# Will this change to a Trainium2 kernel pass its check?

The kernel runs 3 model parts in a row (whispe, codegen350, persimmon) on the 8 cores of one Trainium2 chip. It is written with Tile and Bass and kept as a source tree under src/, which a build step joins into one file. The check builds it, runs it in the instruction-level simulator with the race detector on, and compares the outputs with a reference. The source before the change passes.

## The change

~~~diff
--- a/src/schedule/start1.py
+++ b/src/schedule/start1.py
@@ -17,14 +17,14 @@
     n1.dve_moments(k, 0)
     n1.dve_moments(k, 1)
     n1.dve_scale(k, 0)
+    n1.dve_moments(k, 2)
     consts.dve_columns(k)
+    n1.dve_moments(k, 3)
+    n1.lift(k, 1)
     fold.dve(k)
-    n1.lift(k, 1)
-    for m in (2, 3):
-        n1.dve_moments(k, m)
     n1.dve_moments(k, 4)
+    n1.lift(k, 3)
     n1.dve_moments(k, 5)
-    n1.lift(k, 3)
     n1.dve_scale(k, 5)
     q1.dve_values(k, 0)
     n1.lift(k, 5)
@@ -36,9 +36,9 @@
     consts.act_early(k)
     n1.act_scale(k, 1)
     n1.lift(k, 0)
-    fold.act(k)
     n1.act_scale(k, 2)
     n1.act_scale(k, 3)
+    fold.act(k)
     n1.lift(k, 2)
     n1.act_scale(k, 4)
     q1.act_evacuate(k, 0)
@@ -54,14 +54,15 @@
     consts.pe_columns(k)
     warm.pe(k, 3, 2)
     n1.pe_turn(k, 1)
-    warm.pe(k, 4, 2)
+    warm.pe(k, 2, 2)
     fold.pe(k)
+    n1.pe_turn(k, 2)
+    warm.pe(k, 2, 2)
+    n1.pe_turn(k, 3)
     q1.pe(k, 0)
-    n1.pe_turn(k, 2)
-    n1.pe_turn(k, 3)
+    n1.pe_turn(k, 4)
+    q1.pe(k, 1)
     q1.pe_values(k, 0)
-    q1.pe(k, 1)
-    n1.pe_turn(k, 4)
     n1.pe_turn(k, 5)
     q1.pe_values(k, 1)
     q1.pe(k, 2)
--- a/src/whispe/attention.py
+++ b/src/whispe/attention.py
@@ -56,10 +56,9 @@
             sm.act_exp(k, C, b, a)
             if b and a == 3:
                 sm.lift(k, C, 0)
-    sm.lift(k, C, 1)
-    sm.lift(k, C, 2)
+    for n in (1, 2, 3):
+        sm.lift(k, C, n)
     sm.act_rows(k, C, 2)
-    sm.lift(k, C, 3)
     for a in range(6):
         sm.act_exp(k, C, 2, a)
 def act_lift(k, n):
~~~

## Review

The change reorders the vector, activation and tensor engine sequences in src/schedule/start1.py and the lifts in src/whispe/attention.py. What does the full order of src/schedule/start1.py say for each engine before the change?

~~~text
$ cat -n src/schedule/start1.py | sed -n '1,80p'
1	from src.common import consts
2	from src.common import exchange
3	from src.common import warm
4	from src.whispe import attention as a1
5	from src.whispe import fold
6	from src.whispe import norm_in as n1
7	from src.whispe import qkv as q1
8	def pool(k):
9	    consts.pool_ident(k)
10	    consts.pool_fill(k)
11	    exchange.hello(k)
12	    for m in range(6):
13	        n1.pool_rstd(k, m)
14	    consts.pool_shape(k)
15	def dve(k):
16	    q1.dve_pads(k)
17	    n1.dve_moments(k, 0)
18	    n1.dve_moments(k, 1)
19	    n1.dve_scale(k, 0)
20	    consts.dve_columns(k)
21	    fold.dve(k)
22	    n1.lift(k, 1)
23	    for m in (2, 3):
24	        n1.dve_moments(k, m)
25	    n1.dve_moments(k, 4)
26	    n1.dve_moments(k, 5)
27	    n1.lift(k, 3)
28	    n1.dve_scale(k, 5)
29	    q1.dve_values(k, 0)
30	    n1.lift(k, 5)
31	    q1.dve_values(k, 1)
32	    consts.dve_sel(k)
33	    q1.dve_values(k, 2)
34	    a1.dve_blocks(k)
35	def act(k):
36	    consts.act_early(k)
37	    n1.act_scale(k, 1)
38	    n1.lift(k, 0)
39	    fold.act(k)
40	    n1.act_scale(k, 2)
41	    n1.act_scale(k, 3)
42	    n1.lift(k, 2)
43	    n1.act_scale(k, 4)
44	    q1.act_evacuate(k, 0)
45	    n1.lift(k, 4)
46	    q1.act_evacuate(k, 1)
47	    q1.act_evacuate(k, 2)
48	    a1.act_blocks(k)
49	def pe(k):
50	    k.pe.wait_ge(k.s["c_pool"], 12)
51	    warm.pe(k, 12, 2)
52	    n1.pe_turn(k, 0)
53	    warm.pe(k, 4, 2)
54	    consts.pe_columns(k)
55	    warm.pe(k, 3, 2)
56	    n1.pe_turn(k, 1)
57	    warm.pe(k, 4, 2)
58	    fold.pe(k)
59	    q1.pe(k, 0)
60	    n1.pe_turn(k, 2)
61	    n1.pe_turn(k, 3)
62	    q1.pe_values(k, 0)
63	    q1.pe(k, 1)
64	    n1.pe_turn(k, 4)
65	    n1.pe_turn(k, 5)
66	    q1.pe_values(k, 1)
67	    q1.pe(k, 2)
68	    q1.pe_values(k, 2)
69	    k.pe.wait_ge(k.s["q1_ev"], 12)
70	    k.pe.wait_ge(k.s["q1_pad"], 5)
71	    a1.pe_blocks(k)
~~~

The lines gave the order on pool, dve, act and pe, with pe waiting for q1_ev at 12 and q1_pad at 5 before a1.pe_blocks. What waits, increments and buffers does src/whispe/norm_in.py use in dve_moments, act_scale, lift and pe_turn?

~~~text
$ cat -n src/whispe/norm_in.py | sed -n '1,80p'
1	from src.common.types import ACT, ALU, BF, EPS
2	from src.whispe.config import LIFT_DVE, ON_DVE
3	SEMS = tuple(f"x{m}" for m in range(6)) + ("n1_st", "n1_ag", "n1_pw", "n1_nb", "n1_sd", "n1_sa", "n1_tp", "n1_la", "n1_ld")
4	ACT_TILES = tuple(m for m in range(6) if m not in ON_DVE)
5	LIFT_ACT = tuple(m for m in range(6) if m not in LIFT_DVE)
6	def sp_tokens(k, m):
7	    x = k.ins["whispe_x"].rearrange("(m p) d -> m p d", p=128)
8	    k.sp.dma_start(k.t[f"x{m}"][:], x[m]).then_inc(k.s[f"x{m}"], 16)
9	def dve_moments(k, m):
10	    st, x = k.t["n1_st"], k.t[f"x{m}"]
11	    k.dve.wait_ge(k.s[f"x{m}"], 16)
12	    k.dve.bn_stats(st[:, m, 0:6], x[:, 0:512])
13	    k.dve.bn_stats(st[:, m, 6:12], x[:, 512:1024]).then_inc(k.s["n1_st"], 1)
14	    k.dve.wait_ge(k.s["n1_st"], m + 1)
15	    k.dve.bn_aggr(k.t["n1_mv"][:, m], st[:, m]).then_inc(k.s["n1_ag"], 1)
16	def pool_rstd(k, m):
17	    mv, ve, rs, nb = (k.t["n1_" + x] for x in ("mv", "ve", "rs", "nb"))
18	    k.pool.wait_ge(k.s["n1_ag"], m + 1)
19	    k.pool.tensor_scalar_add(ve[:, m:m + 1], mv[:, m, 1:2], EPS).then_inc(k.s["n1_pw"], 1)
20	    if m == 0:
21	        k.pool.wait_ge(k.s["c_pool"], 3)
22	    k.pool.wait_ge(k.s["n1_pw"], 2 * m + 1)
23	    k.pool.tensor_tensor(rs[:, m:m + 1], ve[:, m:m + 1], k.t["half"][:, 0:1], ALU.pow).then_inc(k.s["n1_pw"], 1)
24	    if m not in ON_DVE:
25	        k.pool.wait_ge(k.s["n1_pw"], 2 * m + 2)
26	        k.pool.tensor_scalar(nb[:, m:m + 1], mv[:, m, 0:1], rs[:, m:m + 1], -1.0, ALU.mult, ALU.mult).then_inc(k.s["n1_nb"], 1)
27	def dve_scale(k, m):
28	    k.dve.wait_ge(k.s["n1_pw"], 2 * m + 2)
29	    if m >= 3:
30	        k.dve.wait_ge(k.s["n1_tp"], m - 2)
31	    mean, rs = k.t["n1_mv"][:, m, 0:1], k.t["n1_rs"][:, m:m + 1]
32	    k.dve.tensor_scalar(k.t[f"n{m % 3}"][:], k.t[f"x{m}"][:], mean, rs, ALU.subtract, ALU.mult).then_inc(k.s["n1_sd"], 1)
33	def act_scale(k, m):
34	    k.act.wait_ge(k.s["n1_nb"], ACT_TILES.index(m) + 1)
35	    if m >= 3:
36	        k.act.wait_ge(k.s["n1_tp"], m - 2)
37	    nb, rs = k.t["n1_nb"][:, m:m + 1], k.t["n1_rs"][:, m:m + 1]
38	    k.act.activation(k.t[f"n{m % 3}"][:], k.t[f"x{m}"][:], ACT.Identity, bias=nb, scale=rs).then_inc(k.s["n1_sa"], 1)
39	def lifted(engine, k, m):
40	    if m in LIFT_DVE:
41	        engine.wait_ge(k.s["n1_ld"], LIFT_DVE.index(m) + 1)
42	    else:
43	        engine.wait_ge(k.s["n1_la"], LIFT_ACT.index(m) + 1)
44	def pe_turn(k, m):
45	    if m in ON_DVE:
46	        k.pe.wait_ge(k.s["n1_sd"], ON_DVE.index(m) + 1)
47	    else:
48	        k.pe.wait_ge(k.s["n1_sa"], ACT_TILES.index(m) + 1)
49	    if m >= 2:
50	        lifted(k.pe, k, m - 2)
51	    out, n = k.bank[m % 2][:].bitcast(BF), k.t[f"n{m % 3}"]
52	    for c in range(8):
53	        turn = k.pe.transpose(out[:, 128 * c:128 * c + 128], n[:, c::8], k.t["ident"][:])
54	    turn.then_inc(k.s["n1_tp"], 1)
55	def lift(k, m):
56	    src = k.bank[m % 2][:].bitcast(BF).rearrange("p (c t) -> p c t", c=8)
57	    out = k.t["hT"][:, :, 128 * m:128 * m + 128]
58	    if m in LIFT_DVE:
59	        k.dve.wait_ge(k.s["n1_tp"], m + 1)
60	        k.dve.tensor_copy(out, src).then_inc(k.s["n1_ld"], 1)
61	    else:
62	        k.act.wait_ge(k.s["n1_tp"], m + 1)
63	        k.act.copy(out, src).then_inc(k.s["n1_la"], 1)
~~~

The order of the four engines in src/schedule/start1.py is known, and fold.dve and fold.act change place in it, while fold.pe stays behind pe_turn 1 and a shorter warm.pe. What waits, increments and buffers does src/whispe/fold.py use?

~~~text
$ cat -n src/whispe/fold.py | sed -n '1,80p'
1	from src.common.plan import COL
2	from src.common.types import ACT
3	SEMS = ("q1_wf", "q1_fs", "q1_fb")
4	def dve(k):
5	    g = COL["whispe_g_a"]
6	    k.dve.wait_ge(k.s["w0"], 48)
7	    k.dve.wait_ge(k.s["c_vec"], 2)
8	    for c in range(8):
9	        k.dve.tensor_scalar_mul(k.t["wf1"][:, :, c], k.t["wqkv1"][:, :, c], k.t["vf"][:, g + c:g + c + 1]).then_inc(k.s["q1_wf"], 1)
10	def pe(k):
11	    w, bank = k.t["wqkv1"], k.bank[7]
12	    k.pe.wait_ge(k.s["w0"], 48)
13	    k.pe.wait_ge(k.s["c_vec"], 2)
14	    for i in (0, 1):
15	        for c in range(8):
16	            k.pe.matmul(bank[:, i:i + 1], w[:, i, c], k.t["vb"][:, c:c + 1], start=c == 0, stop=c == 7)
17	    k.pe.matmul(bank[0:1, 128:256], k.t["ones"][0:1, 0:1], k.t["bv"][:], start=True, stop=False)
18	    for c in range(8):
19	        mm = k.pe.matmul(bank[0:1, 128:256], k.t["vb"][:, c:c + 1], w[:, 2, c], start=False, stop=c == 7)
20	    mm.then_inc(k.s["q1_fs"], 1)
21	def act(k):
22	    vf, bank = k.t["vf"], k.bank[7]
23	    k.act.wait_ge(k.s["q1_fs"], 1)
24	    k.act.wait_ge(k.s["c_vec"], 2)
25	    for i, n in enumerate("qk"):
26	        b = COL["whispe_b_" + n]
27	        k.act.activation(k.t["qb1"][:, i:i + 1], bank[:, i:i + 1], ACT.Identity, bias=vf[:, b:b + 1]).then_inc(k.s["q1_fb"], 1)
28	    k.act.copy(k.t["vb1"][:], bank[0:1, 128:256]).then_inc(k.s["q1_fb"], 1)
~~~

The order in src/schedule/start1.py shows q1.pe and q1.pe_values exchanged with pe_turn by the change. What waits, increments and banks does src/whispe/qkv.py use in these functions?

~~~text
$ cat -n src/whispe/qkv.py | sed -n '1,80p'
1	from src.common.types import ACT
2	SEMS = ("q1_mm", "q1_ev", "q1_vv", "q1_pad")
3	def dve_pads(k):
4	    for h in (0, 1):
5	        pad = slice(64 - 64 * h, 128 - 64 * h)
6	        k.dve.memset(k.t[f"q1{h}"][pad], 0.0).then_inc(k.s["q1_pad"], 1)
7	        k.dve.memset(k.t[f"k1{h}"][pad], 1.0).then_inc(k.s["q1_pad"], 1)
8	    k.dve.memset(k.t["v1"][:, :, :, 64:65], 1.0).then_inc(k.s["q1_pad"], 1)
9	def pe(k, j):
10	    if j == 0:
11	        k.pe.wait_ge(k.s["c_vec"], 2)
12	    if j == 1:
13	        k.pe.wait_ge(k.s["q1_fb"], 3)
14	    if j == 2:
15	        k.pe.wait_ge(k.s["q1_ev"], 4)
16	        k.pe.wait_ge(k.s["q1_vv"], 1)
17	    k.pe.wait_ge(k.s["n1_la"], j + 1)
18	    k.pe.wait_ge(k.s["n1_ld"], j + 1)
19	    for i in (0, 1):
20	        for c in range(8):
21	            if j == 0 and i == 0:
22	                k.pe.wait_ge(k.s["q1_wf"], c + 1)
23	            out = k.bank[2 + 3 * (j % 2) + i][:, 0:256]
24	            mm = k.pe.matmul(out, k.t["wf1"][:, i, c], k.t["hT"][:, c, 256 * j:256 * j + 256], start=c == 0, stop=c == 7)
25	        mm.then_inc(k.s["q1_mm"], 1)
26	def pe_values(k, j):
27	    if j == 0:
28	        k.pe.wait_ge(k.s["q1_fb"], 3)
29	    for u in (0, 1):
30	        out, t0 = k.bank[4 + 3 * (j % 2)][:, 128 * u:128 * u + 128], 256 * j + 128 * u
31	        k.pe.matmul(out, k.t["ones"][0:1, :], k.t["vb1"][:], start=True, stop=False)
32	        for c in range(8):
33	            mm = k.pe.matmul(out, k.t["hT"][:, c, t0:t0 + 128], k.t["wf1"][:, 2, c], start=False, stop=c == 7)
34	    mm.then_inc(k.s["q1_mm"], 1)
35	def act_evacuate(k, j):
36	    if j == 0:
37	        k.act.wait_ge(k.s["q1_fb"], 3)
38	    for i, n in enumerate("qk"):
39	        k.act.wait_ge(k.s["q1_mm"], 3 * j + i + 1)
40	        bank = k.bank[2 + 3 * (j % 2) + i]
41	        for h in (0, 1):
42	            r = slice(64 * h, 64 * h + 64)
43	            k.act.activation(k.t[f"{n}1{h}"][r, 256 * j:256 * j + 256], bank[r, 0:256], ACT.Identity, bias=k.t["qb1"][r, i:i + 1]).then_inc(k.s["q1_ev"], 1)
44	def dve_values(k, j):
45	    k.dve.wait_ge(k.s["q1_mm"], 3 * j + 3)
46	    src = k.bank[4 + 3 * (j % 2)][:, 0:256].rearrange("p (t h e) -> p t h e", t=2, h=2)
47	    k.dve.tensor_copy(k.t["v1"][:, 2 * j:2 * j + 2, :, 0:64], src).then_inc(k.s["q1_vv"], 1)
~~~

The lines of src/whispe/qkv.py show the new pe order puts q1_mm increments 3 and 4 in q1.pe(1), ahead of q1.pe_values(0), while dve_values(0) waits for 3. The hazards are that read of bank 4, the evacuation counts, banks 5 and 7, and lift 3 against act_rows. The order in src/schedule/start1.py ends dve, act and pe with the blocks of src/whispe/attention.py, where the change also moves lift 3 before act_rows. What do the functions of src/whispe/attention.py say on each engine?

~~~text
$ cat -n src/whispe/attention.py | sed -n '1,80p'
1	from src.common import softmax as sm
2	from src.common import warm
3	from src.whispe.config import Attn as C
4	SEMS = sm.sems(C)
5	def pe_blocks(k):
6	    first, second = slice(0, 2), slice(2, 4)
7	    sm.pe_scores(k, C, 0)
8	    warm.pe(k, 3, 5)
9	    sm.pe_scores(k, C, 1)
10	    warm.pe(k, 3, 5)
11	    sm.pe_scores(k, C, 2)
12	    for b in (0, 1):
13	        sm.pe_rows(k, C, b)
14	        if b == 0:
15	            warm.pe(k, 1, 5)
16	        sm.pe_scores(k, C, 2 * b + 3, first)
17	        for a in range(6):
18	            sm.pe_logits(k, C, b, a)
19	            if a == 1:
20	                sm.pe_scores(k, C, 2 * b + 3, second)
21	                if b:
22	                    sm.pe_mix(k, C, 0)
23	            if b == 0 and a in (3, 5):
24	                sm.pe_scores(k, C, 4, second if a == 5 else first)
25	            if b and a == 3:
26	                sm.pe_turn(k, C, 0)
27	                sm.pe_mix(k, C, 1)
28	    sm.pe_turn(k, C, 1)
29	    for n in (2, 3):
30	        sm.pe_mix(k, C, n)
31	        if n == 2:
32	            sm.pe_rows(k, C, 2)
33	            k.pe.wait_ge(k.s["a1_mx"], 24)
34	        warm.pe(k, n, 2)
35	        sm.pe_turn(k, C, n)
36	def pe_logits(k, a):
37	    sm.pe_logits(k, C, 2, a)
38	def pe_mix(k, n):
39	    sm.pe_mix(k, C, n)
40	def pe_turn(k, n):
41	    sm.pe_turn(k, C, n)
42	def dve_blocks(k):
43	    for n in (0, 1, 2, 3):
44	        sm.dve_max(k, C, n)
45	    for n in (0, 1):
46	        sm.dve_max(k, C, n + 4)
47	        sm.dve_norm(k, C, n)
48	    for n in (2, 3):
49	        sm.dve_norm(k, C, n)
50	def dve_norm(k, n):
51	    sm.dve_norm(k, C, n)
52	def act_blocks(k):
53	    for b in (0, 1):
54	        sm.act_rows(k, C, b)
55	        for a in range(6):
56	            sm.act_exp(k, C, b, a)
57	            if b and a == 3:
58	                sm.lift(k, C, 0)
59	    sm.lift(k, C, 1)
60	    sm.lift(k, C, 2)
61	    sm.act_rows(k, C, 2)
62	    sm.lift(k, C, 3)
63	    for a in range(6):
64	        sm.act_exp(k, C, 2, a)
65	def act_lift(k, n):
66	    sm.lift(k, C, n)
~~~

The change moves dve_moments 2 ahead of consts.dve_columns and keeps consts.pe_columns before pe_turn 1. Which waits and increments link the columns of src/common/consts.py across engines?

~~~text
$ cat -n src/common/consts.py | sed -n '1,80p'
1	from src.common.plan import EARLY, LATE
2	from src.common.types import ALU, AX
3	NEG = -(2.0 ** 100)
4	SEMS = ("c_pool", "c_ld0", "c_ld1", "c_ld2", "c_cols", "c_vec", "c_sel")
5	IDENT, FILLED, SHAPED = 2, 12, 19
6	def _row(k, queue, dst, name, sem):
7	    queue.dma_start(dst, k.ins[name].rearrange("(o n) -> o n", o=1)).then_inc(k.s[sem], 16)
8	def act_early(k):
9	    for name, _, cols, first in EARLY:
10	        _row(k, k.act, k.t["vrow0"][:, 128 * first:128 * (first + cols)], name, "c_ld0")
11	    _row(k, k.act, k.t["bv"][:], "whispe_b_v", "c_ld0")
12	def sp_rows(k):
13	    for dst, name in (("bo", "whispe_b_o"), ("bd1", "whispe_b_down"), ("bd2", "codegen350_b_down"), ("bd3", "persimmon_b_down")):
14	        _row(k, k.sp, k.t[dst][:], name, "c_ld1")
15	def sp_late(k):
16	    for name, parts, cols, first in LATE:
17	        src = k.ins[name].rearrange("(h p k) -> p h k", h=parts, p=128)
18	        at = first - 10
19	        dst = k.t["vb"][:, at:at + parts * cols].rearrange("p (h k) -> p h k", h=parts)
20	        k.sp.dma_start(dst, src).then_inc(k.s["c_ld2"], 16)
21	def sp_angles(k):
22	    for name in ("cos", "sin"):
23	        k.sp.dma_start(k.t[name][:], k.ins["codegen350_" + name].rearrange("(p m) d -> p m d", p=128)).then_inc(k.s["c_ld1"], 16)
24	def pe_columns(k):
25	    k.pe.wait_ge(k.s["c_ld0"], 16 * 5)
26	    for name, _, cols, first in EARLY:
27	        row = k.t["vrow0"][:, 128 * first:128 * (first + cols)]
28	        for j in range(cols):
29	            mm = k.pe.matmul(k.bank[6][:, first + j:first + j + 1], row[:, j::cols], k.t["ones"][0:1, 0:1], start=True, stop=True)
30	    mm.then_inc(k.s["c_cols"], 1)
31	def dve_columns(k):
32	    k.dve.wait_ge(k.s["c_cols"], 1)
33	    k.dve.tensor_copy(k.t["vf"][:, 0:18], k.bank[6][:, 0:18]).then_inc(k.s["c_vec"], 1)
34	    k.dve.tensor_copy(k.t["vb"][:, 0:8], k.bank[6][:, 8:16]).then_inc(k.s["c_vec"], 1)
35	def pool_columns(k):
36	    k.pool.wait_ge(k.s["c_ld2"], 16 * len(LATE))
37	    k.pool.wait_ge(k.s["c_vec"], 2)
38	    k.pool.tensor_copy(k.t["vf"][:, 18:98], k.t["vb"][:, 8:88]).then_inc(k.s["c_vec"], 1)
39	    k.pool.wait_ge(k.s["c_vec"], 3)
40	def pool_ident(k):
41	    s = k.s["c_pool"]
42	    k.pool.memset(k.t["ident"][:], 1.0).then_inc(s, 1)
43	    k.pool.wait_ge(s, 1)
44	    k.pool.affine_select(k.t["ident"][:], k.t["ident"][:], [[-1, 128]], ALU.is_equal, 0.0, base=0, channel_multiplier=1).then_inc(s, 1)
45	def pool_fill(k):
46	    t, s = k.t, k.s["c_pool"]
47	    for name, value in (("half", -0.5), ("ones", 1.0), ("sel", 0.0), ("seltmp", 1.0), ("mask", 0.0), ("maskT", 0.0), ("spread", 1.0)):
48	        k.pool.memset(t[name][:], value).then_inc(s, 1)
49	    k.pool.memset(t["swap"][:, :, 0], -1.0).then_inc(s, 1)
50	    k.pool.memset(t["swap"][:, :, 1], 1.0).then_inc(s, 1)
51	    k.pool.memset(t["cosT"][:], 1.0).then_inc(s, 1)
52	def pool_shape(k):
53	    t, s = k.t, k.s["c_pool"]
54	    k.pool.wait_ge(s, FILLED)
55	    k.pool.affine_select(t["seltmp"][:], t["seltmp"][:], [[1, 16], [16, 8]], ALU.is_equal, 0.0, base=0, channel_multiplier=-1).then_inc(s, 1)
56	    for name, sign in (("mask", 1), ("maskT", -1)):
57	        k.pool.affine_select(t[name][:], t[name][:], [[-sign, 128]], ALU.is_ge, NEG, base=0, channel_multiplier=sign).then_inc(s, 1)
58	    for e in (0, 1):
59	        k.pool.affine_select(t["swap"][:, :, e], t["swap"][:, :, e], [[-2, 64]], ALU.is_equal, 0.0, base=e - 1, channel_multiplier=1).then_inc(s, 1)
60	    k.pool.affine_select(t["spread"][:, :, 0], t["spread"][:, :, 0], [[0, 2], [-1, 16], [0, 2]], ALU.is_equal, 0.0, base=0, channel_multiplier=1).then_inc(s, 1)
61	    k.pool.affine_select(t["spread"][:, :, 1], t["spread"][:, :, 1], [[0, 2], [0, 16], [0, 2]], ALU.is_equal, 0.0, base=-16, channel_multiplier=1).then_inc(s, 1)
62	def dve_sel(k):
63	    k.dve.wait_ge(k.s["c_pool"], FILLED + 1)
64	    with k.nc.allow_low_precision("sums of one 1 and zeros"):
65	        k.dve.tensor_reduce(k.t["sel"][:, 80:96], k.t["seltmp"][:], AX.X, ALU.add).then_inc(k.s["c_sel"], 1)
~~~

The columns lines show c_cols at 1 guarding bank 6 and c_vec at 2 raised by dve_columns, with c_ld0 fed from the act queue in act_early. The lift order of the attention remains open. Where does the rows result live in src/common/softmax.py, and can lift 3 ahead of act_rows 2 form a cycle?

~~~text
$ cat -n src/common/softmax.py | sed -n '1,80p'
1	from src.common.types import ACT, ALU, AX, BF
2	COUNTS = ("sc", "mx", "nm", "rw", "re", "lg", "ex", "av", "rc", "mn", "tr", "lf")
3	SCALE = 0.125
4	def sems(c):
5	    return tuple(f"{c.p}_{x}" for x in COUNTS)
6	def first_run(c, b):
7	    return sum(len(r) for r in c.runs[:b])
8	def pe_scores(k, c, n, part=slice(None)):
9	    m, count = c.tiles[n], len(c.pieces[n])
10	    for r in range(count)[part]:
11	        h, k0, k1 = c.pieces[n][r]
12	        i = count * n + r
13	        if i >= len(c.sbanks):
14	            k.pe.wait_ge(k.s[c.p + "_mx"], i - len(c.sbanks) + 1)
15	        rows, bank = slice(64 * h, 64 * h + 64), k.bank[c.sbanks[i % len(c.sbanks)]]
16	        q, keys = k.t[f"q{c.layer}{h}"], k.t[f"k{c.layer}{h}"]
17	        mm = k.pe.matmul(bank[:, 0:k1 - k0], q[rows, 128 * m:128 * m + 128], keys[rows, k0:k1], start=True, stop=not c.causal)
18	        if c.causal:
19	            mm = k.pe.matmul(bank[:, k1 - k0 - 128:k1 - k0], k.t["ident"][:], k.t["mask"][:], start=False, stop=True)
20	        mm.then_inc(k.s[c.p + "_sc"], 1)
21	def dve_max(k, c, n):
22	    count, nm = len(c.pieces[n]), k.t[c.p + "_nm"]
23	    for r, (h, k0, k1) in enumerate(c.pieces[n]):
24	        i = count * n + r
25	        k.dve.wait_ge(k.s[c.p + "_sc"], i + 1)
26	        src = k.bank[c.sbanks[i % len(c.sbanks)]][:, 0:k1 - k0]
27	        if c.parts == 1:
28	            k.dve.tensor_reduce(nm[:, n, h:h + 1], src, AX.X, ALU.max, negate=True).then_inc(k.s[c.p + "_mx"], 1)
29	        else:
30	            mx = k.t[c.p + "_mx"]
31	            k.dve.tensor_reduce(mx[:, n, h, r // 2:r // 2 + 1], src, AX.X, ALU.max).then_inc(k.s[c.p + "_mx"], 1)
32	    if c.parts == 2:
33	        k.dve.wait_ge(k.s[c.p + "_mx"], count * (n + 1))
34	        k.dve.tensor_reduce(nm[:, n], k.t[c.p + "_mx"][:, n], AX.X, ALU.max, negate=True).then_inc(k.s[c.p + "_nm"], 1)
35	def pe_rows(k, c, b):
36	    r0 = first_run(c, b)
37	    bank, nm = k.bank[c.lbanks[r0 % 2]], k.t[c.p + "_nm"]
38	    if c.parts == 1:
39	        k.pe.wait_ge(k.s[c.p + "_mx"], len(c.pieces[0]) * (2 * b + 2))
40	    else:
41	        k.pe.wait_ge(k.s[c.p + "_nm"], 2 * b + 2)
42	    if r0 >= 2:
43	        k.pe.wait_ge(k.s[c.p + "_ex"], r0 - 1)
44	    for u in (0, 1):
45	        for h in (0, 1):
46	            pad = 64 - 64 * h
47	            mm = k.pe.matmul(bank[pad:pad + 1, 128 * u:128 * u + 128], nm[:, 2 * b + u, h:h + 1], k.t["ident"][:], start=True, stop=True)
48	    mm.then_inc(k.s[c.p + "_rw"], 1)
49	def act_rows(k, c, b):
50	    bank, j = k.bank[c.lbanks[first_run(c, b) % 2]], c.blocks[b]
51	    k.act.wait_ge(k.s[c.p + "_rw"], b + 1)
52	    for h in (0, 1):
53	        pad = slice(64 - 64 * h, 65 - 64 * h)
54	        k.act.copy(k.t[f"q{c.layer}{h}"][pad, 256 * j:256 * j + 256], bank[pad, 0:256]).then_inc(k.s[c.p + "_re"], 1)
55	def pe_logits(k, c, b, a):
56	    r, j = first_run(c, b) + a, c.blocks[b]
57	    h, tiles = c.runs[b][a]
58	    bank, q, keys = k.bank[c.lbanks[r % 2]], k.t[f"q{c.layer}{h}"], k.t[f"k{c.layer}{h}"]
59	    if a == 0:
60	        k.pe.wait_ge(k.s[c.p + "_re"], 2 * b + 2)
61	    elif r >= 2:
62	        k.pe.wait_ge(k.s[c.p + "_ex"], r - 1)
63	    at = 0
64	    for kt, _, q0, w, masked in tiles:
65	        q1 = 256 * j + q0
66	        mm = k.pe.matmul(bank[:, at:at + w], keys[:, 128 * kt:128 * kt + 128], q[:, q1:q1 + w], start=True, stop=not masked)
67	        if masked:
68	            mm = k.pe.matmul(bank[:, at:at + 128], k.t["ident"][:], k.t["maskT"][:], start=False, stop=True)
69	        at += w
70	    mm.then_inc(k.s[c.p + "_lg"], 1)
71	def act_exp(k, c, b, a):
72	    r = first_run(c, b) + a
73	    h, tiles = c.runs[b][a]
74	    width, col = sum(t[3] for t in tiles), tiles[0][1]
75	    if b >= 2 and a == 0:
76	        k.act.wait_ge(k.s[c.p + "_av"], 2 * b - 2)
77	    k.act.wait_ge(k.s[c.p + "_lg"], r + 1)
78	    k.act.activation(k.t[f"pT{c.layer}{b % 2}"][:, h, col:col + width], k.bank[c.lbanks[r % 2]][:, 0:width], ACT.Exp, scale=SCALE).then_inc(k.s[c.p + "_ex"], 1)
79	def pe_mix(k, c, n):
80	    b = n // 2
~~~

Lines 35 to 60 show the rows written to the bank lbanks[first_run % 2] and copied by act_rows, with _re awaited by pe_logits of the same block. Do pe_mix, dve_norm, pe_turn and lift below line 78 depend on _re or on act_rows?

~~~text
$ cat -n src/common/softmax.py | sed -n '79,130p'
79	def pe_mix(k, c, n):
80	    b = n // 2
81	    pT, v, bank = k.t[f"pT{c.layer}{b % 2}"], k.t[f"v{c.layer}"], k.bank[c.mbank]
82	    k.pe.wait_ge(k.s[c.p + "_ex"], first_run(c, b + 1))
83	    if n:
84	        k.pe.wait_ge(k.s[c.p + "_mn"], n)
85	    for h in (0, 1):
86	        for kt in c.keys[n]:
87	            p = c.column(n, kt)
88	            mm = k.pe.matmul(bank[:, 128 * h:128 * h + 65], pT[:, h, p:p + 128], v[:, kt, h, 0:65], start=kt == 0, stop=kt == c.keys[n][-1])
89	    mm.then_inc(k.s[c.p + "_av"], 1)
90	def dve_norm(k, c, n):
91	    bank, rc = k.bank[c.mbank][:, 0:256].rearrange("p (h e) -> p h e", h=2), k.t[c.p + "_rc"]
92	    k.dve.wait_ge(k.s[c.p + "_av"], n + 1)
93	    k.dve.reciprocal(rc[:, n], bank[:, :, 64]).then_inc(k.s[c.p + "_rc"], 1)
94	    if n >= 2:
95	        k.dve.wait_ge(k.s[c.p + "_tr"], n - 1)
96	    k.dve.wait_ge(k.s[c.p + "_rc"], n + 1)
97	    out = k.t[f"mix{c.layer}"][:, n % 2].rearrange("p (h e) -> p h e", h=2)
98	    k.dve.tensor_tensor(out, bank[:, :, 0:64], rc[:, n].unsqueeze(2).broadcast_to([128, 2, 64]), ALU.mult).then_inc(k.s[c.p + "_mn"], 1)
99	def pe_turn(k, c, n):
100	    k.pe.wait_ge(k.s[c.p + "_mn"], n + 1)
101	    if n:
102	        k.pe.wait_ge(k.s[c.p + "_lf"], n)
103	    k.pe.transpose(k.bank[c.tbank][:].bitcast(BF)[:, 0:128], k.t[f"mix{c.layer}"][:, n % 2], k.t["ident"][:]).then_inc(k.s[c.p + "_tr"], 1)
104	def lift(k, c, n):
105	    engine, copy = (k.dve, k.dve.tensor_copy) if c.lift_on_dve else (k.act, k.act.copy)
106	    engine.wait_ge(k.s[c.p + "_tr"], n + 1)
107	    out, pattern, sizes = c.lifted(k, n)
108	    copy(out, k.bank[c.tbank][:].bitcast(BF)[:, 0:128].rearrange(pattern, **sizes)).then_inc(k.s[c.p + "_lf"], 1)
109	def act_preload(k):
110	    k.act.activation(k.t["act0"][0:1, 0:1], k.t["half"][0:1, 0:1], ACT.Exp)
~~~

Lines 79 to 108 of softmax.py show lift 3 needing _tr at 4, which needs _mn at 4 and _lf at 3, and no wait on _re. The bank 4 read in dve_values 0 remains. What do the libraries say about reads of PSUM that was never written?

~~~text
$ grep -rnE 'unwritten|never written|not (been )?written|[Uu]ninitiali[sz]ed|before .*written' lib/concourse
(library or docs, not printed)
~~~

The timing of the early bank 4 read could decide the name of the report. Whether bank 4 already holds any write before q1.pe_values(0) bears on the choice between an unwritten read and a race. The other open matter is what warm.pe writes on each of its turns. What is in src/common/warm.py?

~~~text
$ grep -rnE . src/common/warm.py
1:def pe(k, count, bank):
2:    rhs = k.t["ones"][:].unsqueeze(1).broadcast_to([128, 4, 128])
3:    for _ in range(count):
4:        k.pe.matmul(k.bank[bank][:].rearrange("p (a b) -> p a b", a=4), k.t["ident"][:], rhs, start=True, stop=True)
~~~

Bank 4 has no write in start1 before q1.pe_values(0): n1.pe_turn uses banks 0 and 1, warm.pe bank 2, consts bank 6, fold bank 7, q1.pe banks 2, 3, 5 and 6. bass_interp_rust.pyi line 462 concerns unwritten reads. Does that text set PSUM reads or race detection apart?

~~~text
$ cat -n lib/concourse/bass_interp_rust.pyi | sed -n '440,482p'
(library or docs, not printed)
~~~

bass_interp_rust.pyi lines 461 to 465 mention neither PSUM nor race detection. The name likely depends on when dve_values(0) starts, after dve_scale 5, against the writes of both halves of bank 4 in q1.pe_values(0). The lines read give no start times, so the choice between an unwritten read and a race stays open. What does the check report for the changed kernel?

## Verdict

1. The change reorders dve, act and pe in start1.py, and in attention.py puts lift 3 before act_rows 2.
2. Before, pe ran q1.pe(0), q1.pe_values(0), q1.pe(1), so q1_mm 1 and 2 were q and k, and 3 the values; dve_values(0) waits for 3 (qkv.py 45) and reads bank 4.
3. Now q1.pe(1) precedes q1.pe_values(0): its first increment gives 3, its second 4, and the values give 5. The wait for 3 is met before bank 4 is written.
4. No other order helps: pe_turn(5), behind q1.pe_values(0), raises n1_tp to 6, which lift(5) awaits only after dve_values(0). In start1 nothing earlier writes bank 4: n1.pe_turn uses 0 and 1, warm 2, consts 6, fold 7, q1.pe 2, 3, 5, 6.
5. act_evacuate(1) waits for 4 and 5, each after its bank 5 or 6 write: closed.
6. Bank 7: q1_fb at 3 (qkv.py 13) covers fold. Bank 6: c_vec at 2 covers its reader.
7. Lift 3 needs a1_tr at 4, which needs a1_re from blocks 0 and 1 but not from act_rows 2: no cycle.
8. Start-phase waits form no cycle on the lines read.
9. Still open: which report comes first. The dve read likely starts before both halves of bank 4 are written, giving an unwritten read.

Forecast: bad read.

## The check

~~~text
tile_stack_whispe_codegen350_persimmon.py: 42 modules, 1779 lines
E   concourse.bass_interp.WorkerFailure: Worker process crashed during simulation: 1 (exit code 1), 2 (exit code 1), 3 (exit code 1), 4 (exit code 1), 5 (exit code 1), 6 (exit code 1), 7 (exit code 1), 8 (exit code 1)
E   Worker 1 raised RuntimeError: Attempt to read data for psum tensor bank4 (id: 5) accessed memory that's uninitialized [len(self.mem_ids) = 8]
E   caused by RuntimeError: in instruction I-692: OpDebugInfo(OpDebugInfoData { op_name: None, tensorizer_id: None, filename: Some("tile_stack_whispe_codegen350_persimmon.py"), lineno: Some(1176), bass_funcname: Some("whispe_qkv__dve_values"), kernel_name: Some("test_tile_stack_whispe_codegen350_persimmon:timed_kernel"), 
E   (The other workers' errors are in this exception's `raised`, and on stderr.)
1 failed
~~~

## Finding the cause

The check named an uninitialized read of bank4 in dve_values by worker 1, and all eight workers crashed, which answers the question on the first report. The cure could follow the new pe order in the counts that wait on q1_mm. What exact order do the changed pe, act and dve functions of start1.py now hold?

~~~text
$ cat -n src/schedule/start1.py | sed -n '15,72p'
15	def dve(k):
16	    q1.dve_pads(k)
17	    n1.dve_moments(k, 0)
18	    n1.dve_moments(k, 1)
19	    n1.dve_scale(k, 0)
20	    n1.dve_moments(k, 2)
21	    consts.dve_columns(k)
22	    n1.dve_moments(k, 3)
23	    n1.lift(k, 1)
24	    fold.dve(k)
25	    n1.dve_moments(k, 4)
26	    n1.lift(k, 3)
27	    n1.dve_moments(k, 5)
28	    n1.dve_scale(k, 5)
29	    q1.dve_values(k, 0)
30	    n1.lift(k, 5)
31	    q1.dve_values(k, 1)
32	    consts.dve_sel(k)
33	    q1.dve_values(k, 2)
34	    a1.dve_blocks(k)
35	def act(k):
36	    consts.act_early(k)
37	    n1.act_scale(k, 1)
38	    n1.lift(k, 0)
39	    n1.act_scale(k, 2)
40	    n1.act_scale(k, 3)
41	    fold.act(k)
42	    n1.lift(k, 2)
43	    n1.act_scale(k, 4)
44	    q1.act_evacuate(k, 0)
45	    n1.lift(k, 4)
46	    q1.act_evacuate(k, 1)
47	    q1.act_evacuate(k, 2)
48	    a1.act_blocks(k)
49	def pe(k):
50	    k.pe.wait_ge(k.s["c_pool"], 12)
51	    warm.pe(k, 12, 2)
52	    n1.pe_turn(k, 0)
53	    warm.pe(k, 4, 2)
54	    consts.pe_columns(k)
55	    warm.pe(k, 3, 2)
56	    n1.pe_turn(k, 1)
57	    warm.pe(k, 2, 2)
58	    fold.pe(k)
59	    n1.pe_turn(k, 2)
60	    warm.pe(k, 2, 2)
61	    n1.pe_turn(k, 3)
62	    q1.pe(k, 0)
63	    n1.pe_turn(k, 4)
64	    q1.pe(k, 1)
65	    q1.pe_values(k, 0)
66	    n1.pe_turn(k, 5)
67	    q1.pe_values(k, 1)
68	    q1.pe(k, 2)
69	    q1.pe_values(k, 2)
70	    k.pe.wait_ge(k.s["q1_ev"], 12)
71	    k.pe.wait_ge(k.s["q1_pad"], 5)
72	    a1.pe_blocks(k)
~~~

The printed order has q1.pe(1) at line 64 ahead of q1.pe_values(0) at line 65, so q1_mm rises to 2, 4, 5, 6, 8 and 9 after the six qkv steps. The waits of qkv.py lines 39 and 45 still count the old order. Does the kernel pass once those waits follow the new order?

The message names an uninitialized read of bank4 in dve_values. The change set q1.pe(1) at start1.py line 64, before q1.pe_values(0) at line 65. q1.pe raises q1_mm twice and pe_values once (qkv.py 25 and 34), so q1.pe(0) gives 1 and 2, q1.pe(1) gives 3 and 4, and pe_values(0) gives 5. dve_values(0) still waits for 3 (line 45) and reads bank 4 after the first half of q1.pe(1), before pe_values(0) has filled it. Under the new order the queries and keys of the three blocks end at 1 and 2, 3 and 4, 7 and 8, and the values at 5, 6 and 9. The patch sets the waits of lines 39 and 45 to these counts and leaves the new order as it is.

~~~diff
--- a/src/whispe/qkv.py
+++ b/src/whispe/qkv.py
@@ -36,13 +36,13 @@
     if j == 0:
         k.act.wait_ge(k.s["q1_fb"], 3)
     for i, n in enumerate("qk"):
-        k.act.wait_ge(k.s["q1_mm"], 3 * j + i + 1)
+        k.act.wait_ge(k.s["q1_mm"], (1, 3, 7)[j] + i)
         bank = k.bank[2 + 3 * (j % 2) + i]
         for h in (0, 1):
             r = slice(64 * h, 64 * h + 64)
             k.act.activation(k.t[f"{n}1{h}"][r, 256 * j:256 * j + 256], bank[r, 0:256], ACT.Identity, bias=k.t["qb1"][r, i:i + 1]).then_inc(k.s["q1_ev"], 1)
 def dve_values(k, j):
-    k.dve.wait_ge(k.s["q1_mm"], 3 * j + 3)
+    k.dve.wait_ge(k.s["q1_mm"], (5, 6, 9)[j])
     src = k.bank[4 + 3 * (j % 2)][:, 0:256].rearrange("p (t h e) -> p t h e", t=2, h=2)
     k.dve.tensor_copy(k.t["v1"][:, 2 * j:2 * j + 2, :, 0:64], src).then_inc(k.s["q1_vv"], 1)
 
~~~

The kernel likely passes: dve_values(0) waits for 5, which q1.pe_values(0) raises before pe_turn(5), and act_evacuate(1) waits for 3 and 4, raised by q1.pe(1). pe needs nothing from dve_values(0) before it raises 5, so no cycle of waits is likely.

~~~text
tile_stack_whispe_codegen350_persimmon.py: 42 modules, 1779 lines
Relative error of output 0 in the simulator: 3.503e-03
Relative error of output 1 in the simulator: 4.930e-03
Relative error of output 2 in the simulator: 5.715e-03
1 passed
~~~

The fix was run again with one part left out at a time (lines of the changed kernel):
- src/whispe/qkv.py:39: not needed, the check passes without it.
- src/whispe/qkv.py:45: needed, the last part left.

What is left of the fix, which passes:

~~~diff
--- a/src/whispe/qkv.py
+++ b/src/whispe/qkv.py
@@ -42,7 +42,7 @@
             r = slice(64 * h, 64 * h + 64)
             k.act.activation(k.t[f"{n}1{h}"][r, 256 * j:256 * j + 256], bank[r, 0:256], ACT.Identity, bias=k.t["qb1"][r, i:i + 1]).then_inc(k.s["q1_ev"], 1)
 def dve_values(k, j):
-    k.dve.wait_ge(k.s["q1_mm"], 3 * j + 3)
+    k.dve.wait_ge(k.s["q1_mm"], (5, 6, 9)[j])
     src = k.bank[4 + 3 * (j % 2)][:, 0:256].rearrange("p (t h e) -> p t h e", t=2, h=2)
     k.dve.tensor_copy(k.t["v1"][:, 2 * j:2 * j + 2, :, 0:64], src).then_inc(k.s["q1_vv"], 1)
 
~~~

## Why

In src/schedule/start1.py the change puts q1.pe(1) ahead of q1.pe_values(0) on pe. In src/whispe/qkv.py q1.pe raises q1_mm twice and pe_values once, so q1_mm reaches 3 and 4 in q1.pe(1) and 5 in pe_values(0). dve_values(0) still waited for 3, so its read of bank 4 was no longer held behind pe_values(0), which fills that bank. Worker 1 reported an uninitialized read of bank4 in dve_values. With only line 45 of qkv.py changed, to 5, 6 and 9, the kernel passed in the new order; of these counts only the 5 is new.

In these runs, the dve_values waits held where each count matched the q1_mm total at the end of its own pe_values, and failed where q1.pe(1) reached dve_values(0)'s count first.

Read before the verdict: src/schedule/start1.py:1-80, src/whispe/norm_in.py:1-80, src/whispe/fold.py:1-80, src/whispe/qkv.py:1-80, src/whispe/attention.py:1-80, src/common/consts.py:1-80, src/common/softmax.py:1-80, src/common/softmax.py:79-130, lib/concourse/bass_interp_rust.pyi:440-482.
